# Will this change to a Trainium2 kernel pass its check?

The kernel runs 4 model parts in a row (deberta, fastc, griffin, zamba) on the 8 cores of one Trainium2 chip. It is written with Tile and Bass and kept as a source tree under src/, which a build step joins into one file. The check builds it, runs it in the instruction-level simulator with the race detector on, and compares the outputs with a reference. The source before the change passes.

## The change

~~~diff
--- a/src/common/warm.py
+++ b/src/common/warm.py
@@ -7,9 +7,11 @@
     k.nc.gpsimd.memset(k.sb("zeros", [128, N], BF)[:], 0.0)
 def keep(k, bank, count):
     on(k, k.ps(bank, [128, N], F32)[:], count)
-def follow(k, bank, tiles):
+def follow(k, bank, tiles, count=2):
     for tile in tiles:
-        k.nc.tensor.matmul(k.ps(bank, [128, 256], F32)[:], lhsT=k["ident32"][: tile.shape[0]], rhs=tile, start=True, stop=True)
+        ps = k.ps(bank, [128, 256], F32)
+        for _ in range(count):
+            k.nc.tensor.matmul(ps[:], lhsT=k["ident32"][: tile.shape[0]], rhs=tile, start=True, stop=True)
 def on(k, ps, count):
     for _ in range(count):
         k.nc.tensor.matmul(ps, lhsT=k["ident"][:], rhs=k["zeros"][:], start=True, stop=True)
--- a/src/griffin/mlp.py
+++ b/src/griffin/mlp.py
@@ -21,20 +21,23 @@
         k.nc.scalar.activation(out=gl[:], in_=t[:], func=AF.Gelu_apprx_tanh)
     def unit(self, m):
         self.k.nc.vector.tensor_tensor(out=self.hid[:, m, :], in0=self.ps[m, 1][:], in1=self.gl[m][:], op=ALU.mult)
-    def gated(self, first=lambda: None, second=lambda: None, third=lambda: None):
+    def gated(self, *between):
+        between = list(between)
+        def other():
+            if between:
+                between.pop(0)()
+        self.product(0, 0)
         self.product(0, 1)
+        other()
+        self.norm()
         self.gate(0)
-        self.product(1, 0)
-        first()
-        self.unit(0)
-        self.product(1, 1)
-        self.gate(1)
-        self.product(2, 0)
-        self.unit(1)
-        second()
-        self.product(2, 1)
-        third()
-        self.gate(2)
+        for m in (1, 2):
+            self.product(m, 0)
+            other()
+            self.unit(m - 1)
+            self.product(m, 1)
+            other()
+            self.gate(m)
         self.unit(2)
     def down(self):
         k, w, hid, part = self.k, self.k.stream.get("g_down"), self.hid, self.k.sb("g_part", [128, KD, HALF])
--- a/src/griffin/recurrent.py
+++ b/src/griffin/recurrent.py
@@ -22,11 +22,11 @@
     act(out=thr[1][both], in_=extra[both], func=AF.Tanh, bias=hb[both, 2:3], scale=0.5)
     act(out=keep[1][e], in_=thr[1][e], func=AF.Exp, bias=hc[e, 1:2], scale=hc[e, 1:2])
     act(out=thi[:], in_=i[:], func=AF.Tanh, bias=hb[:, 1:2], scale=0.5)
-    return keep, (thi, thr[1][f])
+    return keep, (thi, thr[1][f]), [thr[0][:], keep[0][:], thr[1][both], keep[1][e], thi[:]]
 def scan(k, half, sums, ucs, sides):
     nc, dve = k.nc, k.nc.vector
     part = (MAIN, EXT)
-    keep, thi = decay(k, sums)
+    keep, thi, made = decay(k, sums)
     q, iu, trail = ([k.sb("g_" + x, [128, HALF], F32) for _ in part] for x in ("q", "iu", "trail"))
     for i, n in enumerate(part):
         dve.scalar_tensor_tensor(out=q[i][:n], in0=keep[i][:n], scalar=-0.25, in1=keep[i][:n], op0=ALU.mult, op1=ALU.mult)
@@ -45,6 +45,6 @@
         ts = k.sb("g_ts", [128, HALF])
         dve.tensor_tensor(out=ts[:n], in0=trail[i][:n], in1=sides[i][:n], op=ALU.mult)
         sends.append(lambda post=post, ts=ts: post(k, "t", half, ts))
-    k.t["g_trails"], k.t["g_made"] = trail, [keep[0][:], keep[1][:EXT], thi[0][:], trail[0][:]]
+    k.t["g_trails"], k.t["g_made"] = trail, [*made, trail[0][:]]
     return sends
 
--- a/src/schedule.py
+++ b/src/schedule.py
@@ -82,6 +82,7 @@
     g_inproj.prepare(k)
     z_inputs.build_rest(k)
     k.idle(8, True)
+    warm.keep(k, 7, 4)
     g_inproj.residual(k)
     parts = [g_inproj.project(k, half) for half in range(2)]
     k.window.deliver(k["y1"][:])
@@ -101,14 +102,10 @@
         send()
     k.idle(7)
     k.t["g_hiddens"] = hiddens = [g_mlp.Hidden(k, half, banks) for banks in [Banks(k, [0, 1, 2, 3])] for half in range(2)]
-    hiddens[0].product(0, 0)
-    hiddens[0].norm()
-    squares = []
-    hiddens[0].gated(lambda: squares.append(g_output.project(k, 1)))
-    g_output.send_squares(k, 1, squares[0])
+    squares, nothing = [], lambda: None
+    hiddens[0].gated(nothing, lambda: squares.append(g_output.project(k, 1)), lambda: g_output.send_squares(k, 1, squares[0]))
     k.table(ROOT)
     hiddens[0].down()
-    hiddens[1].norm()
 def zamba(k):
     y2, y3 = [export.columns(k, 2, 2, 128, half) for half in range(2)], [export.tile(k, "y3_all", 256) for _ in range(2)]
     last = k["g_hiddens"][1]
@@ -116,8 +113,7 @@
     def block():
         g_mlp.finish(k, 0)
         squares.append(z_inproj.gather(k))
-    last.product(0, 0)
-    last.gated(second=block, third=lambda: z_inproj.send_squares(k, squares[0]))
+    last.gated(lambda: None, block, lambda: z_inproj.send_squares(k, squares[0]))
     k.table(ROOT)
     z_inproj.prepare(k)
     last.down()
~~~

## Review

The diff rewrites gated in src/griffin/mlp.py, moving the calls of product, norm, gate and unit. This read, starting from that hunk, asks what each of these methods emits, which PSUM banks they use, and who else calls them in this file.

~~~text
$ cat -n src/griffin/mlp.py | sed -n '1,75p'
1	from src.common import pipeline, rms
2	from src.common.kit import AF, ALU, BF, F32
3	from src.common.matmul import accumulate, add_up
4	from src.common.pipeline import Product
5	from src.griffin.config import D, EPS, HALF, KD, MH, TOKENS
6	N_BANK = 7
7	class Hidden:
8	    def __init__(self, k, half, banks):
9	        self.k, self.half, self.banks, self.ps, self.gl = k, half, banks, {}, {}
10	        self.hid = k.sb("g_hid", [128, MH, HALF])
11	    def product(self, m, up):
12	        k, w = self.k, self.k.stream.get("g_up" if up else "g_gate")
13	        ps = self.ps[m, up] = self.banks.take([128, HALF], F32)
14	        accumulate(k.nc, ps[:], [(w[:, f, m * 128 : (m + 1) * 128], k[f"g_hall{self.half}"][:, f, :]) for f in range(KD)])
15	    def norm(self):
16	        self.rb = self.k.t[f"g_rb{self.half}"] = rms.inverse(self.k, "g", N_BANK, self.k[f"g_ss{self.half}"], D, EPS)
17	    def gate(self, m):
18	        k, t = self.k, self.k.sb("g_t", [128, HALF], F32)
19	        gl = self.gl[m] = k.sb("g_gl", [128, HALF], F32)
20	        k.nc.vector.tensor_tensor(out=t[:], in0=self.ps[m, 0][:], in1=self.rb[:], op=ALU.mult)
21	        k.nc.scalar.activation(out=gl[:], in_=t[:], func=AF.Gelu_apprx_tanh)
22	    def unit(self, m):
23	        self.k.nc.vector.tensor_tensor(out=self.hid[:, m, :], in0=self.ps[m, 1][:], in1=self.gl[m][:], op=ALU.mult)
24	    def gated(self, first=lambda: None, second=lambda: None, third=lambda: None):
25	        self.product(0, 1)
26	        self.gate(0)
27	        self.product(1, 0)
28	        first()
29	        self.unit(0)
30	        self.product(1, 1)
31	        self.gate(1)
32	        self.product(2, 0)
33	        self.unit(1)
34	        second()
35	        self.product(2, 1)
36	        third()
37	        self.gate(2)
38	        self.unit(2)
39	    def down(self):
40	        k, w, hid, part = self.k, self.k.stream.get("g_down"), self.hid, self.k.sb("g_part", [128, KD, HALF])
41	        products = [Product([(w[:, m, f * 128 : (f + 1) * 128], hid[:, m, :]) for m in range(MH)], part[:, f, :]) for f in range(KD)]
42	        pipeline.run(k, f"g_down{self.half}", products, (4, 5, 6, 7), [w, hid, part], HALF)
43	        k.window.post(f"got{self.half}", part[:], rearrange="R p S t -> S p R t")
44	def finish(k, half):
45	    here = slice(half * HALF, (half + 1) * HALF)
46	    y2T = k["y2T"] if half else k.sb("y2T", [128, TOKENS])
47	    ps, y = k.ps(3 + half, [128, HALF], F32), k.sb("g_y", [128, HALF], F32)
48	    add_up(k, ps[:], k[f"g_got{half}"])
49	    k.nc.vector.tensor_tensor(out=y[:], in0=ps[:], in1=k[f"g_rb{half}"][:], op=ALU.mult)
50	    k.nc.vector.tensor_tensor(out=y2T[:, here], in0=y[:], in1=k["g_x1"][:, here], op=ALU.add)
51	def rows(k, half):
52	    ps, out = k.ps(6, [128, 2, 128], BF), k.sb("g_rows", [128, 2, 128])
53	    for a in range(2):
54	        k.nc.tensor.transpose(ps[:, a, :], k["y2T"][:, half * HALF + a * 128 : half * HALF + (a + 1) * 128], k["ident"][:])
55	    k.nc.vector.tensor_copy(out=out[:], in_=ps[:])
56	    return out
~~~

The lines show it: lines 13 and 47 both place PSUM tiles, product through banks.take and finish in bank 3 + half, while unit reads ps[m, 1]. The diff moves finish(k, 0) ahead of unit(0) of the second half. Read from the schedule.py hunks: in which order do Banks, gated, finish and norm now stand?

~~~text
$ cat -n src/schedule.py | sed -n '70,135p'
70	    f_qkv.run(k, lambda: build_zamba(k))
71	    f_attention.run(k)
72	    f_output.run(k)
73	    f_conv.run(k)
74	    export.store(k, 0, y0)
75	    z_inputs.fold_weights(k)
76	    k.t["y1_root"] = y1 = export.rows(k, 1, 96, 512)
77	    g_inproj.expect(k, y1)
78	    f_ffn.second(k, lambda: (g_inputs.fold_weights(k), k.table(ROOT)))
79	    f_tail.run(k)
80	def griffin(k):
81	    g_inproj.gather(k)
82	    g_inproj.prepare(k)
83	    z_inputs.build_rest(k)
84	    k.idle(8, True)
85	    g_inproj.residual(k)
86	    parts = [g_inproj.project(k, half) for half in range(2)]
87	    k.window.deliver(k["y1"][:])
88	    export.store(k, 1, k["y1_root"])
89	    k.idle(3)
90	    g_channels.expect(k, **z_inproj.destinations(k))
91	    k.table(AF.Exp)
92	    sums = [g_recurrent.gates(k, half, banks) for half, banks in enumerate(((0, 1, 2), (3, 6, 7)))]
93	    sends = [g_recurrent.scan(k, half, sums[half], *parts[half]) for half in range(1)]
94	    for send in sends[0]:
95	        send()
96	    sends.append(g_recurrent.scan(k, 1, sums[1], *parts[1]))
97	    k.table(ROOT)
98	    warm.follow(k, 3, k["g_made"])
99	    g_output.send_squares(k, 0, g_output.project(k, 0))
100	    for send in sends[1]:
101	        send()
102	    k.idle(7)
103	    k.t["g_hiddens"] = hiddens = [g_mlp.Hidden(k, half, banks) for banks in [Banks(k, [0, 1, 2, 3])] for half in range(2)]
104	    hiddens[0].product(0, 0)
105	    hiddens[0].norm()
106	    squares = []
107	    hiddens[0].gated(lambda: squares.append(g_output.project(k, 1)))
108	    g_output.send_squares(k, 1, squares[0])
109	    k.table(ROOT)
110	    hiddens[0].down()
111	    hiddens[1].norm()
112	def zamba(k):
113	    y2, y3 = [export.columns(k, 2, 2, 128, half) for half in range(2)], [export.tile(k, "y3_all", 256) for _ in range(2)]
114	    last = k["g_hiddens"][1]
115	    squares = []
116	    def block():
117	        g_mlp.finish(k, 0)
118	        squares.append(z_inproj.gather(k))
119	    last.product(0, 0)
120	    last.gated(second=block, third=lambda: z_inproj.send_squares(k, squares[0]))
121	    k.table(ROOT)
122	    z_inproj.prepare(k)
123	    last.down()
124	    k.idle(len(k.jobs))
125	    def behind(i):
126	        if i == 0:
127	            z_ssd.split_run(k)
128	            z_inproj.residual(k)
129	            k.stream.advance("z.proj", k["z_h"][0:1, 0, 0:16])
130	        if i == 3:
131	            z_output.expect(k, *y2, *y3)
132	            z_ssd.token_columns(k)
133	            k.window.deliver(g_mlp.rows(k, 0)[:])
134	            export.store(k, 2, y2[0])
135	    z_inproj.project(k, behind)
~~~

Line 13 of src/griffin/mlp.py takes banks through banks.take and line 47 calls k.ps with a fixed bank. Which files define the Banks class, take, ps and sb, so that the rule for two tiles in one bank can be read?

~~~text
$ grep -rnE 'class Banks|def (take|ps|sb|idle|table|follow|keep|product|inverse)\b' src
src/griffin/inproj.py:41:    def product(at, n):
src/griffin/mlp.py:11:    def product(self, m, up):
src/common/warm.py:8:def keep(k, bank, count):
src/common/warm.py:10:def follow(k, bank, tiles):
src/common/kit.py:18:    def sb(self, name, shape, dtype=BF):
src/common/kit.py:22:    def ps(self, bank, shape, dtype=F32):
src/common/kit.py:24:    def table(self, func):
src/common/kit.py:28:    def idle(self, count, act_only=False):
src/common/arena.py:51:    def sb(self, name, shape, dtype):
src/common/arena.py:56:    def ps(self, bank, shape, dtype):
src/common/arena.py:59:class Banks:
src/common/arena.py:62:    def take(self, shape, dtype):
src/common/counts.py:22:    def take(self):
src/common/rms.py:27:def inverse(k, prefix, bank, every, count, eps):
src/fastc/attention.py:19:        def take(dst, src):
src/zamba/output.py:22:        def product(c):
src/zamba/inproj.py:17:def product(k, bank, at, n):
~~~

Line 103 shows one Banks over 0 to 3 for both halves, and lines 116-117 show block calling finish; the grep points to src/common/arena.py:51-62 for sb, ps and take. This read asks how a bank is held: does a second ps in one bank free the first tile, and does Banks rotate in order?

~~~text
$ cat -n src/common/arena.py | sed -n '1,75p'
1	import random
2	from concourse import bass
3	SBUF_BYTES = 192 * 1024
4	BANK_BYTES = 2048
5	BANKS = 8
6	ALIGN = 32
7	TRIES = 400
8	class Span:
9	    def __init__(self, name, nbytes, first, last=None, copies=1):
10	        self.name, self.first, self.last, self.copies = name, first, last or first, copies
11	        self.nbytes = -(-nbytes // ALIGN) * ALIGN
12	def lay_out(spans, stages):
13	    at = {s: i for i, s in enumerate(stages)}
14	    named = {}
15	    for s in spans:
16	        one = named.setdefault(s.name, (s.nbytes, s.copies, []))
17	        assert one[:2] == (s.nbytes, s.copies) and at[s.first] <= at[s.last], s.name
18	        one[2].append((at[s.first], at[s.last]))
19	    def size(item):
20	        return item[1][0] * item[1][1]
21	    def life(item):
22	        return sum(b - a + 1 for a, b in item[1][2])
23	    seed = random.Random(1)
24	    for _ in range(TRIES):
25	        by_size, by_life, noise = seed.uniform(0.5, 2.5), seed.uniform(0, 3), seed.uniform(0, 1)
26	        order = sorted(named.items(), key=lambda x: -(size(x) ** by_size) * life(x) ** by_life * seed.uniform(1 - noise / 2, 1 + noise))
27	        plan, peak = place(order)
28	        if peak <= SBUF_BYTES:
29	            return plan
30	    use = [sum(size(item) for item in named.items() if any(a <= i <= b for a, b in item[1][2])) // 1024 for i in range(len(stages))]
31	    raise AssertionError(f"no plan fits: KB used by stage are {dict(zip(stages, use))}")
32	def place(items):
33	    placed, plan = [], {}
34	    for name, (nbytes, copies, lives) in items:
35	        size = nbytes * copies
36	        busy = sorted((o, o + n) for o, n, other in placed if any(x <= b and a <= y for a, b in lives for x, y in other))
37	        off = 0
38	        for lo, hi in busy:
39	            if off + size <= lo:
40	                break
41	            off = max(off, hi)
42	        placed.append((off, size, lives))
43	        plan[name] = (off, nbytes, copies)
44	    return plan, max(o + n for o, n, _ in placed)
45	class Arena:
46	    def __init__(self, tc, stack, spans, stages):
47	        self.plan = lay_out(spans, stages)
48	        self.turn = {}
49	        self.sbuf = stack.enter_context(tc.tile_pool(name="arena", bufs=1))
50	        self.psum = stack.enter_context(tc.tile_pool(name="banks", bufs=1, space=bass.MemoryType.PSUM))
51	    def sb(self, name, shape, dtype):
52	        off, nbytes, copies = self.plan[name]
53	        i = self.turn.get(name, 0)
54	        self.turn[name] = i + 1
55	        return self.sbuf.tile(shape, dtype, name=f"{name}_{i}", tag=f"{name}_{i}", offset=off + nbytes * (i % copies))
56	    def ps(self, bank, shape, dtype):
57	        i = self.turn["bank"] = self.turn.get("bank", 0) + 1
58	        return self.psum.tile(shape, dtype, name=f"ps{i}", tag=f"ps{i}", offset=bank * BANK_BYTES)
59	class Banks:
60	    def __init__(self, kit, banks, width=1):
61	        self.kit, self.banks, self.width, self.i = kit, banks, width, 0
62	    def take(self, shape, dtype):
63	        bank = self.banks[self.i % len(self.banks)]
64	        self.i += 1
65	        return self.kit.ps(bank, shape, dtype)
~~~

Arena.ps pins a tile at bank times BANK_BYTES with a fresh tag, and take cycles through the list: counting lines 13 and 103, the twelve products start at bank 0, so the second half's (0, 1), the eighth, gets bank 3. Which library lines decide what happens when a tile with an offset lands on an older one?

~~~text
$ grep -rnE 'offset=|overlap|released|stale|Deadlock|cycle' lib/concourse/tile.py
(library or docs, not printed)
~~~

The grep in lib/concourse/tile.py showed an overlaps flag at lines 596 and 2147 but no rule for a pinned tile landing on an older one. Where else in the library is that rule, on overlapping tiles, their release and their slot waits, written?

~~~text
$ grep -rnE 'offset: (int|Optional)|def tile\(|overlapp?ing tile|[Oo]verlap.*(tile|slot|release)|(tile|slot).*overlap|wait.*release|release.*(wait|tile)' lib/concourse
(library or docs, not printed)
~~~

The grep showed the rule's likely home: lib/concourse/tile_rust.pyi lines 111-128 declare tile with an offset argument. Arena.ps passes that argument. Do the lines around it say whether an older tile at the same bytes is made to end first, and what a later read of the older tile gives?

~~~text
$ cat -n lib/concourse/tile_rust.pyi | sed -n '108,187p'
(library or docs, not printed)
~~~

Those stub lines only declare the offset argument; they do not say what a read of an older tile at the same bytes gives. Where in docs is the rule for tiles placed at an offset, the wait of a new tile on an older one's release, and the deadlock this can build?

~~~text
$ grep -rnE 'offset=|pinned|explicit offset|overlap.*tile|tile.*overlap|deadlock|wait(s)? for .*release|releas' docs
(library or docs, not printed)
~~~

The grep answered with docs/trainium-docs/programming-models/02-tile.md, lines 48 to 65 on hand-placed tiles, where overlapping tiles are allowed and a first write waits for users of the earlier tiles. Does this passage state what becomes of an older tile that is read after the newer tile is written?

~~~text
$ cat -n docs/trainium-docs/programming-models/02-tile.md | sed -n '46,66p'
(library or docs, not printed)
~~~

Line 48 of 02-tile.md showed that, for tiles placed by offset, a first write waits for the last use of the tiles written earlier on the same bytes, so finish's add_up would wait for unit(0), which is emitted later on the vector queue. Does src fix each engine to program order, or is Tile free to reorder unit(0) ahead?

~~~text
$ grep -rnE 'TileContext|manual_schedule|manual_order|priority|schedul|reorder|Banks\(|Arena\(' src
src/main.py:1:from src import schedule
src/main.py:9:    schedule.run(tc, ins, outs)
src/griffin/inproj.py:15:    norms.turn(k, Banks(k, [6]), y1[:], KB, evac)
src/griffin/inproj.py:39:    banks, first = Banks(k, [0, 1, 2, 3]), half * HALF
src/griffin/inproj.py:51:    conv = Banks(k, [4, 5])
src/deberta/output.py:20:    norms.turn_affine(k, Banks(k, [4, 5]), n[:], hT, lambda i: cols.at("ga", i), lambda i: cols.at("ba", i))
src/deberta/inputs.py:38:    banks = Banks(k, [4, 5, 6, 7])
src/deberta/qkv.py:23:    banks = Banks(k, [4, 5, 6])
src/schedule.py:103:    k.t["g_hiddens"] = hiddens = [g_mlp.Hidden(k, half, banks) for banks in [Banks(k, [0, 1, 2, 3])] for half in range(2)]
src/schedule.py:165:        k.arena = Arena(tc, stack, spans + [load.span() for load in loads], STAGES)
src/schedule.py:167:        stack.enter_context(tc.manual_schedule())
src/fastc/conv.py:12:    norms.turn_affine(k, Banks(k, [4, 5]), n[:], hT, lambda f: cols.at("g_c", f), lambda f: cols.at("b_c", f), order=k["f_perm"][:])
src/fastc/conv.py:26:    wide(k, Banks(k, [2, 3, 6, 7]), 2 * KD, WIN, weight, lambda kt: hT[:, kt, :], KD, evac)
src/fastc/conv.py:38:    banks = Banks(k, [4, 5])
src/fastc/ffn.py:12:    norms.turn_affine(k, Banks(k, [4, 5]), n[:], hT, lambda f: cols.at(f"g_f{i}", f), lambda f: cols.at(f"b_f{i}", f))
src/fastc/qkv.py:18:    norms.turn_affine(k, Banks(k, [4, 5]), n[:], parts, lambda f: cols.at("g_a", f), lambda f: cols.at("b_a", f))
src/fastc/qkv.py:37:    banks = Banks(k, [0, 1, 2, 3])
src/zamba/inproj.py:25:    banks, conv, taken = k.t.setdefault("z_banks", Banks(k, [0, 1, 2, 3])), Banks(k, [4, 5]), {}
~~~

Line 167 of src/schedule.py showed manual_schedule around the kernel, which likely keeps each engine in program order. The second hazard of the diff is warm.follow reading the made list: which tiles and partition ranges does decay in src/griffin/recurrent.py put there?

~~~text
$ cat -n src/griffin/recurrent.py | sed -n '1,50p'
1	from src.common.kit import AF, ALU, F32
2	from src.common.matmul import accumulate
3	from src.griffin import channels
4	from src.griffin.config import EXT, HALF, KR, MAIN
5	TINY = 1e-30
6	def gates(k, half, banks):
7	    w, every, out = k.stream.get("g_ri"), k[f"g_u{half}"], []
8	    for (at, n), bank in zip(((0, MAIN), (2 * MAIN, 2 * EXT), (MAIN, MAIN)), banks):
9	        ps = k.ps(bank, [128, HALF], F32)
10	        accumulate(k.nc, ps[:n], [(w[:, c, at : at + n], every[:, c, :]) for c in range(KR)])
11	        out.append(ps)
12	    return out
13	def decay(k, sums):
14	    act, hb, hc = k.nc.scalar.activation, k["g_hb"], k["g_hc"]
15	    thr, keep = ([k.sb("g_" + n, [128, HALF], F32) for _ in range(2)] for n in ("thr", "keep"))
16	    thi = k.sb("g_thi", [128, HALF], F32)
17	    r, extra, i = sums
18	    e, f = slice(0, EXT), slice(EXT, 2 * EXT)
19	    act(out=thr[0][:], in_=r[:], func=AF.Tanh, bias=hb[:, 0:1], scale=0.5)
20	    act(out=keep[0][:], in_=thr[0][:], func=AF.Exp, bias=hc[:, 0:1], scale=hc[:, 0:1])
21	    both = slice(0, 2 * EXT)
22	    act(out=thr[1][both], in_=extra[both], func=AF.Tanh, bias=hb[both, 2:3], scale=0.5)
23	    act(out=keep[1][e], in_=thr[1][e], func=AF.Exp, bias=hc[e, 1:2], scale=hc[e, 1:2])
24	    act(out=thi[:], in_=i[:], func=AF.Tanh, bias=hb[:, 1:2], scale=0.5)
25	    return keep, (thi, thr[1][f])
26	def scan(k, half, sums, ucs, sides):
27	    nc, dve = k.nc, k.nc.vector
28	    part = (MAIN, EXT)
29	    keep, thi = decay(k, sums)
30	    q, iu, trail = ([k.sb("g_" + x, [128, HALF], F32) for _ in part] for x in ("q", "iu", "trail"))
31	    for i, n in enumerate(part):
32	        dve.scalar_tensor_tensor(out=q[i][:n], in0=keep[i][:n], scalar=-0.25, in1=keep[i][:n], op0=ALU.mult, op1=ALU.mult)
33	        dve.tensor_scalar(out=q[i][:n], in0=q[i][:n], scalar1=0.25, scalar2=TINY, op0=ALU.add, op1=ALU.max)
34	    for i, n in enumerate(part):
35	        nc.scalar.activation(out=q[i][:n], in_=q[i][:n], func=AF.Sqrt)
36	    e = slice(0, EXT)
37	    dve.tensor_scalar(out=iu[1][e], in0=thi[1], scalar1=1.0, scalar2=None, op0=ALU.add)
38	    dve.tensor_tensor(out=iu[1][e], in0=iu[1][e], in1=ucs[1][e], op=ALU.mult)
39	    dve.scalar_tensor_tensor(out=iu[0][:], in0=thi[0][:], scalar=1.0, in1=ucs[0][:], op0=ALU.add, op1=ALU.mult)
40	    sends = []
41	    for i, (n, post) in enumerate(zip(part, (channels.post_main, channels.post_extra))):
42	        start = k["g_trails"][i][:n, HALF - 1 :] if half else 0.0
43	        dve.tensor_tensor(out=iu[i][:n], in0=iu[i][:n], in1=q[i][:n], op=ALU.mult)
44	        dve.tensor_tensor_scan(out=trail[i][:n], data0=keep[i][:n], data1=iu[i][:n], initial=start, op0=ALU.mult, op1=ALU.add)
45	        ts = k.sb("g_ts", [128, HALF])
46	        dve.tensor_tensor(out=ts[:n], in0=trail[i][:n], in1=sides[i][:n], op=ALU.mult)
47	        sends.append(lambda post=post, ts=ts: post(k, "t", half, ts))
48	    k.t["g_trails"], k.t["g_made"] = trail, [keep[0][:], keep[1][:EXT], thi[0][:], trail[0][:]]
49	    return sends
~~~

Lines 15-25 showed that the tiles of made are activation outputs and its ranges start at partition 0; thr and keep's SBUF copies and stages were not shown. For the bank 3 hazard the deciding point is line 167 of src/schedule.py: does manual_schedule hold each engine to program order?

~~~text
$ grep -rnE 'manual_schedule|Deadlock detected' docs/trainium-docs/programming-models/02-tile.md
(library or docs, not printed)
~~~

The grep answered: lines 184 and 206 of 02-tile.md say that inside a manual_schedule region with no engines argument all engines keep the written order, and that the compile stops where the slot an instruction wants can be freed only by one written after it on that same engine. The copies and stages of thr and keep, and the banks of g_output.project and both send_squares, remain unread. Does the check on the changed kernel stop at the bank 3 wait?

## Verdict

1. The change moves block, hence g_mlp.finish(k, 0), in the second half's gated from after unit(1) to after product(1, 0) and before unit(0).
2. Banks over [0, 1, 2, 3] is shared by both halves (src/schedule.py line 103) and take cycles (src/common/arena.py lines 62-65). The first half takes 0, 1, 2, 3, 0, 1. The second takes 2 for (0, 0), 3 for (0, 1) and 0 for (1, 0).
3. finish(k, 0) opens a tile in bank 3 + 0 (src/griffin/mlp.py line 47), the bytes of ps[0, 1]. Before the change unit(0) had already read ps[0, 1]. Now unit(0) is still to come.
4. Tile makes the first write of the new tile, in add_up (line 48), wait for the last use of ps[0, 1], which is unit(0) on vector (line 23). But finish's vector instruction at line 49 reads the result of add_up and stands ahead of unit(0) on vector. manual_schedule (src/schedule.py line 167) keeps the written order, so add_up waits for unit(0), unit(0) stands behind line 49, and line 49 waits for add_up. Line 206 of 02-tile.md names a stopped compile for such a wait within one engine; this cycle runs over tensor and vector, and it likely stops the build as well.
5. Open: the copies and stages of the tiles in made, the banks used by g_output.project and both send_squares, and bank 7 for warm.keep and norm. They were not read and weigh less than the cycle.

Forecast: deadlock.

## The check

~~~text
tile_stack_deberta_fastc_griffin_zamba.py: 50 modules, 2083 lines
E   concourse.bass_interp.DeadlockException: Deadlock detected!
E   Tile ps174_4143 (needed by I-4145, InstMatmult from src/common/matmul.py:7) is waiting for a slot of tag 'ps174' (without tag= or offset=, a tile's tag is its name) of pool 'banks' (bufs=1); live tiles on the bytes of that tag's free slots: ps171_4116.
E   If tiles on the same bytes must be live at the same time, give one of them other bytes, for example with offset= or a larger ring window.
Core 0 deadlocked waiting for tile slot ps174_4143 (space=PSUM, bytes=262144, tag=Some("ps174_banks_100")) in I-4145
(cores stuck: [0]; every core's waits and its program are in check.log)
1 failed
~~~

## Finding the cause

The result showed tile ps174 waiting for ps171, still live, in a matmul from src/common/matmul.py:7. Both halves now open a tile after product(1, 0). Which instructions in check.log write and read ps171 and ps174, and from which source lines?

~~~text
$ grep -rnE 'ps17[0-6]_' check.log
10234:Core 0 deadlocked waiting for tile slot ps174_4143 (space=PSUM, bytes=262144, tag=Some("ps174_banks_100")) in instruction I-4145
19287:E   Tile ps174_4143 (needed by I-4145, InstMatmult from src/common/matmul.py:7) is waiting for a slot of tag 'ps174' (without tag= or offset=, a tile's tag is its name) of pool 'banks' (bufs=1); live tiles on the bytes of that tag's free slots: ps171_4116.
~~~

The output answered in part: I-4145 is a matmul from src/common/matmul.py:7 that needs ps174, likely the add_up of finish(k, 0); its inputs and the writers of ps171 were not shown. block also calls z_inproj.gather, and send_squares follows it. Which banks do these two take, and from which tiles do they read?

~~~text
$ cat -n src/zamba/inproj.py | sed -n '1,75p'
1	from src.common import rms
2	from src.common.arena import Banks
3	from src.common.kit import AF, ALU, F32, ds
4	from src.common.matmul import accumulate
5	from src.common.taps import convolve
6	from src.zamba.config import BLOCK, CH, EPS, HEADS, KB, PAD, STATE, TILES, TOKENS
7	def destinations(k):
8	    return {"z_h": k.sb("z_h", [128, KB, TOKENS])[:], "z_ss": k.sb("z_ss8", [8, TOKENS], F32)[:]}
9	def gather(k):
10	    own = k["y2T"][:, :TOKENS]
11	    k.window.post("z_h", own, repeat="R p t -> S p R t")
12	    return rms.squares(k, "z", own, True)
13	def send_squares(k, sq):
14	    k.window.post("z_ss", rms.add_squares(k, "z", 7, sq)[:], repeat="R p t -> S (R p) t")
15	def residual(k):
16	    k.nc.gpsimd.tensor_copy(out=k.sb("z_x", [128, 2, TOKENS])[:], in_=k["z_h"][:, ds((k.rank("gpsimd") % 4) * 2, 2), :])
17	def product(k, bank, at, n):
18	    ps = bank.take([128, TOKENS], F32)
19	    accumulate(k.nc, ps[:n], [(k["z_wf"][:, f, at : at + n], k["z_h"][:, f, :]) for f in range(KB)])
20	    return ps
21	def prepare(k):
22	    k.nc.gpsimd.memset(k.sb("z_u", [128, TILES, TOKENS + PAD + 1])[:, :, :PAD], 0.0)
23	def project(k, between):
24	    nc, u, uc = k.nc, k["z_u"], k.sb("z_uc", [128, TILES, TOKENS])
25	    banks, conv, taken = k.t.setdefault("z_banks", Banks(k, [0, 1, 2, 3])), Banks(k, [4, 5]), {}
26	    small = product(k, banks, 2 * CH + 2 * STATE, HEADS)
27	    rb = rms.inverse(k, "z", 6, k["z_ss8"], BLOCK, EPS)
28	    sums = [product(k, banks, CH + i * 128, 128) for i in range(2)]
29	    dt = step_sizes(k, small, rb)
30	    k.table(AF.Exp)
31	    def leave(i):
32	        nc.vector.tensor_tensor(out=u[:, i, PAD : PAD + TOKENS], in0=sums[i][:], in1=rb[:], op=ALU.mult)
33	    def silu(i):
34	        ps, th = taken[i]
35	        nc.vector.scalar_tensor_tensor(out=uc[:, i, :], in0=th[:], scalar=1.0, in1=ps[:], op0=ALU.add, op1=ALU.mult)
36	    leave(0)
37	    for i in range(TILES):
38	        if i + 2 < TILES:
39	            sums.append(product(k, banks, CH + (i + 2) * 128, 128))
40	        if i + 1 < TILES:
41	            leave(i + 1)
42	        if i == 0:
43	            running_sums(k, dt)
44	        ps, th = taken[i] = conv.take([128, TOKENS], F32), k.sb("z_ct", [128, TOKENS], F32)
45	        convolve(k, ps[:], k["z_diag"][:, i], u[:, i], TOKENS)
46	        nc.scalar.activation(out=th[:], in_=ps[:], func=AF.Tanh)
47	        if i:
48	            silu(i - 1)
49	        between(i)
50	    silu(TILES - 1)
51	def gate(k, h):
52	    nc, gz, gzo = k.nc, k["z_gz"], k["z_gzo"]
53	    t, th = k.sb("z_t", [128, 2, 128], F32), k.sb("z_th", [128, 2, 128], F32)
54	    ps = product(k, k["z_banks"], h * 128, 128)
55	    nc.vector.scalar_tensor_tensor(out=t[:], in0=ps[:].rearrange("p (a t) -> p a t", a=2), scalar=0.5, in1=k["z_rb"][:].rearrange("p (a t) -> p a t", a=2), op0=ALU.mult, op1=ALU.mult)
56	    nc.scalar.activation(out=th[:], in_=t[:], func=AF.Tanh)
57	    def rest():
58	        nc.vector.scalar_tensor_tensor(out=gz[:, :, h, :], in0=th[:], scalar=1.0, in1=t[:], op0=ALU.add, op1=ALU.mult)
59	        gain = k["z_cols_"].at("g_o", h)
60	        if h % 2:
61	            nc.scalar.activation(out=gzo[:, :, h, :], in_=gz[:, :, h, :], func=AF.Copy, scale=gain)
62	        else:
63	            nc.gpsimd.tensor_scalar(out=gzo[:, :, h, :], in0=gz[:, :, h, :], scalar1=gain, scalar2=1.0, op0=ALU.mult, op1=ALU.mult)
64	    return rest
65	def gates(k, between):
66	    k.sb("z_gz", [128, 2, HEADS, 128], F32)
67	    k.sb("z_gzo", [128, 2, HEADS, 128], F32)
68	    rest = None
69	    for h in range(HEADS):
70	        after = gate(k, h)
71	        if rest:
72	            rest()
73	        between(h)
74	        rest = after
75	    rest()
~~~

Answer: send_squares adds in bank 7 through rms.add_squares at line 14, while gather posts y2T and calls rms.squares at lines 9-12; y2T is written by finish. Does rms.squares take any PSUM bank, and which bank do inverse and add_squares write and when do they give it up?

~~~text
$ cat -n src/common/rms.py | sed -n '1,50p'
1	from src.common.arena import Span
2	from src.common.kit import AF, ALU, BF, F32, ROOT
3	def spans(prefix, n, first, last, factors=1, wide=1, sums=1):
4	    return [Span(f"{prefix}_sq", 2 * n * wide, first, last, copies=2), Span(f"{prefix}_ss", 4 * n, first, last, copies=sums),
5	            Span(f"{prefix}_rms", 4 * n // 128, first, last, copies=sums), Span(f"{prefix}_rb", 4 * n, first, last, copies=factors)]
6	def squares(k, prefix, tile, on_dve=False):
7	    sq = k.sb(f"{prefix}_sq", list(tile.shape), BF)
8	    if on_dve:
9	        k.nc.vector.tensor_tensor(out=sq[:], in0=tile, in1=tile, op=ALU.mult)
10	    else:
11	        k.nc.scalar.activation(out=sq[:], in_=tile, func=AF.Square)
12	    return sq
13	def add_squares(k, prefix, bank, sq):
14	    n, pieces = sq.shape[-1], [sq[:]] if len(sq.shape) == 2 else [sq[:, i, :] for i in range(sq.shape[1])]
15	    ps, row = k.ps(bank, [128, n], F32), k.sb(f"{prefix}_ss", [1, n], F32)
16	    for i, piece in enumerate(pieces):
17	        k.nc.tensor.matmul(ps[:1], lhsT=k["ones"][:, 0:1], rhs=piece, start=i == 0, stop=i == len(pieces) - 1)
18	    k.nc.vector.tensor_copy(out=row[:], in_=ps[:1])
19	    return row
20	def factors(k, prefix, bank, every, count, eps):
21	    tiles = every.shape[1] // 128
22	    ps, r = k.ps(bank, [128, tiles], F32), k.sb(f"{prefix}_rms", [128, tiles], F32)
23	    for t in range(tiles):
24	        k.nc.tensor.matmul(ps[:, t : t + 1], lhsT=every[:, t * 128 : (t + 1) * 128], rhs=k["ones8"][:, 0:1], start=True, stop=True)
25	    k.nc.scalar.activation(out=r[:], in_=ps[:], func=ROOT, bias=k[f"eps{eps}"][:], scale=1.0 / count)
26	    return r
27	def inverse(k, prefix, bank, every, count, eps):
28	    n = every.shape[1]
29	    ps, rb = k.ps(bank, [128, n], F32), k.sb(f"{prefix}_rb", [128, n], F32)
30	    k.nc.tensor.matmul(ps[:], lhsT=k["ones8"][:], rhs=every[:], start=True, stop=True)
31	    k.nc.scalar.activation(out=rb[:], in_=ps[:], func=ROOT, bias=k[f"eps{eps}"][:], scale=1.0 / count)
32	    return rb
~~~

A candidate cure gives finish(k, 0) a bank outside 0 to 3, or runs block one place later. down uses banks 4 to 7 through pipeline.run at line 42 of src/griffin/mlp.py. Does pipeline.run finish reading every bank before it returns, and does it emit warm-up matmuls into a bank?

~~~text
$ cat -n src/common/pipeline.py | sed -n '1,50p'
1	from src.common.kit import F32
2	class Product:
3	    def __init__(self, pairs, out):
4	        self.pairs, self.out = pairs, out
5	def run(k, name, products, banks, tiles, n):
6	    nc, counts = k.nc, k.counts.take()
7	    ps = [k.ps(bank, [128, n], F32) for bank in banks]
8	    left, done = [], {}
9	    with k.tc.tile_critical(name=name, done=done):
10	        for i, p in enumerate(products):
11	            slot, engine = ps[i % len(ps)], ("dve", "act")[i % 2]
12	            if i >= len(ps):
13	                counts.wait("pe", left[i - len(ps)])
14	            last = len(p.pairs) - 1
15	            for j, (lhsT, rhs) in enumerate(p.pairs):
16	                dst = slot[:] if len(rhs.shape) == 2 else slot[:].rearrange("p (a b) -> p a b", a=rhs.shape[1])
17	                inst = nc.tensor.matmul(dst, lhsT=lhsT, rhs=rhs, start=j == 0, stop=j == last)
18	            counts.wait(engine, counts.tick("pe", inst))
19	            src = slot[:] if len(p.out.shape) == 2 else slot[:].rearrange("p (a b) -> p a b", a=p.out.shape[1])
20	            inst = nc.scalar.copy(out=p.out, in_=src) if engine == "act" else nc.vector.tensor_copy(out=p.out, in_=src)
21	            left.append(counts.tick(engine, inst))
22	        done.update(counts.done([*tiles, *ps]))
~~~

The lines showed that squares takes no bank, that inverse and add_squares each hold one bank until one reader has run, and that run emits every copy out of banks 4 to 7 before it returns, with no warm-up matmuls. Which other places in src open PSUM tiles by bank, so that a bank free at finish(k, 0) can be chosen?

~~~text
$ grep -rnE 'k\.ps\(|kit\.ps\(|self\.ps\(|finish\(k|warm\.(keep|follow|on)\(' src
src/griffin/output.py:8:    ps = k.ps(6, [128, HALF], F32)
src/griffin/inproj.py:19:    ps, row = k.ps(7, [128, OWN], F32), k.sb("g_row", [1, OWN], F32)
src/griffin/inproj.py:24:    ps, rb = k.ps(6 + half, [128, HALF], F32), k.sb("g_rin", [128, HALF], F32)
src/griffin/mlp.py:47:def finish(k, half):
src/griffin/mlp.py:50:    ps, y = k.ps(3 + half, [128, HALF], F32), k.sb("g_y", [128, HALF], F32)
src/griffin/mlp.py:55:    ps, out = k.ps(6, [128, 2, 128], BF), k.sb("g_rows", [128, 2, 128])
src/griffin/recurrent.py:9:        ps = k.ps(bank, [128, HALF], F32)
src/deberta/inputs.py:43:        warm.keep(k, 3, 3)
src/deberta/attention.py:11:    outs, banks = [k.sb("d_mix01", [128, 2, Q]), k.sb("d_mix2", [64, 2, Q])], [k.ps(bank, [128, 512], F32) for bank in (6, 7)]
src/deberta/attention.py:36:        warm.keep(k, 1, 2)
src/schedule.py:85:    warm.keep(k, 7, 4)
src/schedule.py:99:    warm.follow(k, 3, k["g_made"])
src/schedule.py:114:        g_mlp.finish(k, 0)
src/schedule.py:141:    g_mlp.finish(k, 1)
src/schedule.py:151:    warm.keep(k, 4, 6)
src/schedule.py:153:        k.window.deliver(z_output.finish(k, t)[:], 2 + t)
src/common/warm.py:9:    on(k, k.ps(bank, [128, N], F32)[:], count)
src/common/warm.py:12:        ps = k.ps(bank, [128, 256], F32)
src/common/arena.py:65:        return self.kit.ps(bank, shape, dtype)
src/common/mlp.py:15:    first(k, b, hT, hid, [k.ps(i, [128, CHUNK], F32) for i in wide], [k.ps(i, [128, TILES, hT.shape[2]], BF) for i in turned])
src/common/rms.py:15:    ps, row = k.ps(bank, [128, n], F32), k.sb(f"{prefix}_ss", [1, n], F32)
src/common/rms.py:22:    ps, r = k.ps(bank, [128, tiles], F32), k.sb(f"{prefix}_rms", [128, tiles], F32)
src/common/rms.py:29:    ps, rb = k.ps(bank, [128, n], F32), k.sb(f"{prefix}_rb", [128, n], F32)
src/common/vectors.py:10:        ps = k.ps(banks[lo // 512 % len(banks)], [128, 512], F32)
src/common/columns.py:25:        turned = k.ps(bank, [128, self.n], BF)
src/common/fold.py:10:        ps = k.ps(BANKS[kt % 2], [128, 512], F32)
src/common/fold.py:21:        ps = k.ps(BANKS[0], [128, n_k, n], F32)
src/common/matmul.py:15:    return [(lo, k.ps(bank, [128, min(BANK, width - lo)], F32)[:n]) for bank, lo in zip(banks, range(0, width, BANK))]
src/common/softmax.py:26:        self.sc = [k.ps(2 * i, [128, 1024], F32) for i in range(SLOTS)]
src/common/softmax.py:27:        self.tr = [k.ps(4 + i, [128, KT, QT], BF) for i in range(2)]
src/common/pipeline.py:7:    ps = [k.ps(bank, [128, n], F32) for bank in banks]
src/common/norms.py:14:    warm.keep(k, WARM_BANK, dummies)
src/fastc/inputs.py:47:        ps = k.ps(2 + i, [128, 768], BF)
src/fastc/conv.py:32:    ps = k.ps(0, [128, D], F32)
src/fastc/attention.py:9:    nc, banks, bias = k.nc, [k.ps(bank, [128, 512], F32) for bank in (6, 7)], k["f_cols_"].at("bv")
src/fastc/attention.py:44:    warm.keep(k, 3, 9)
src/fastc/qkv.py:62:    warm.keep(k, 3, WAIT)
src/zamba/output.py:13:    ps, x = k.ps(6, [128, TT, OWN], BF), k.sb("z_xrows", [128, TT, OWN])
src/zamba/output.py:28:def finish(k, t):
src/zamba/output.py:29:    ps, out = k.ps(t, [128, OWN], F32), k.sb("y3", [128, OWN])
(42 lines in all)
~~~

The printed part of that list (40 of 42 lines) showed bank 4 opened by number near here through finish(k, 1), later at line 141 of src/schedule.py; down's run also holds banks 4 to 7 but emits its copies before it returns. Does finish(k, 0) in bank 4 clear the cycle and let the kernel pass?

The message names I-4145, which needs ps174 and waits for ps171 on the same bytes; by the order of the tiles it is the first add_up matmul of finish(k, 0). By the cycle of Banks, ps171 is the second half's ps[0, 1] in bank 3: ps172 is norm's tile, ps173 product(1, 0), ps174 finish in bank 3 + 0. The new gated runs block straight after product(1, 0), ahead of unit(0), because the change passes block as the second entry of between. unit(0) is the last reader of ps[0, 1], but on vector it stands behind the multiplication in finish, which needs the add_up. manual_schedule keeps that order, so the matmul and unit(0) wait on each other. Before the change, block ran after unit(1), when bank 3 was free.

~~~diff
--- a/src/griffin/mlp.py
+++ b/src/griffin/mlp.py
@@ -47,7 +47,7 @@
 def finish(k, half):
     here = slice(half * HALF, (half + 1) * HALF)
     y2T = k["y2T"] if half else k.sb("y2T", [128, TOKENS])
-    ps, y = k.ps(3 + half, [128, HALF], F32), k.sb("g_y", [128, HALF], F32)
+    ps, y = k.ps(4, [128, HALF], F32), k.sb("g_y", [128, HALF], F32)
     add_up(k, ps[:], k[f"g_got{half}"])
     k.nc.vector.tensor_tensor(out=y[:], in0=ps[:], in1=k[f"g_rb{half}"][:], op=ALU.mult)
     k.nc.vector.tensor_tensor(out=y2T[:, here], in0=y[:], in1=k["g_x1"][:, here], op=ALU.add)
~~~

The build likely gets past I-4145, since bank 4 was last used by the first half's down, whose copies are emitted before block, and its next user, the second half's down, comes after finish has read its tile. The kernel then likely passes the simulator and the comparison.

~~~text
tile_stack_deberta_fastc_griffin_zamba.py: 50 modules, 2083 lines
Relative error of output 0 in the simulator: 3.491e-03
Relative error of output 1 in the simulator: 4.755e-03
Relative error of output 2 in the simulator: 7.027e-03
Relative error of output 3 in the simulator: 8.076e-03
1 passed
~~~

## Why

In src/griffin/mlp.py, finish(k, 0) opened its PSUM tile, ps174, in bank 3. By the order of takes from Banks, the second half's ps[0, 1], the build's ps171, lay there too. The change ran block, and so finish, after product(1, 0) but before unit(0), which reads ps[0, 1] on vector. I-4145, the first add_up matmul, waited for ps171; finish's vector multiplication needed add_up's result and was written ahead of unit(0), inside manual_schedule. Tile's scheduler reported the deadlock at the build. Changing only finish's bank to 4, with the new order kept, gave a pass, which bears out the shared bank.

In these runs, finish(k, 0) in bank 3 failed when written before the second half's unit(0); it held in bank 3 written after it, as in the source before, and in bank 4 written before it.

Read before the verdict: src/griffin/mlp.py:1-75, src/schedule.py:70-135, src/common/arena.py:1-75, lib/concourse/tile_rust.pyi:108-187, docs/trainium-docs/programming-models/02-tile.md:46-66, src/griffin/recurrent.py:1-50.
